# Will this change to a Trainium2 kernel pass its check?

The kernel runs 3 model parts in a row (gptneo, yuan, nllbd) on the 8 cores of one Trainium2 chip. It is written with Tile and Bass and kept as a source tree under src/, which a build step joins into one file. The check builds it, runs it in the instruction-level simulator with the race detector on, and compares the outputs with a reference. The source before the change passes.

## The change

~~~diff
--- a/src/common/arena.py
+++ b/src/common/arena.py
@@ -22,7 +22,9 @@
         ("p0", [128, 128], F32), ("p1", [128, 128], F32), ("pn", [128, 256], BF16), ("pt", [128, 256], BF16),
         ("pd", [128, 8, 256], BF16),
     )),
-    (E, 8192, (("y1_all", [128, 16, 70], F32),)),
+    (E, 8192, (
+        ("all_x1", [128, 8, 70], F32), ("parts_z", [128, 8, 128], BF16), ("all_z", [128, 8, 128], BF16),
+    )),
     (E + 8192, 16384, (("spread", [128, 8, 1024], BF16),)),
     (D, 24576, (("pick", [8, 8, 128], BF16), ("causal", [128, 128], BF16))),
     (E + 8192, 16384, (
@@ -40,20 +42,21 @@
         ("p3", [128, 2, 384], BF16), ("inv3", [128, 2, 128], BF16), ("pt3", [128, 2, 384], BF16),
         ("shift3", [128, 2], F32), ("tot3", [128, 2], F32), ("mixt3", [128, 128], BF16), ("mixtc", [128, 128], BF16),
         ("own_x2", [128, 128], F32), ("msg_x2", [128, 70], F32), ("msg_x3", [128, 70], F32),
-        ("own_x3", [128, 128], F32), ("x_own3", [128, 64], F32), ("hidt3", [128, 512], BF16),
-        ("part3", [128, 8, 128], BF16), ("y2", [128, 128], BF16),
+        ("own_x3", [128, 128], F32), ("hidt3", [128, 512], BF16),
+        ("part3", [128, 8, 128], BF16), ("y2", [128, 128], BF16), ("z", [128, 128], BF16),
     )),
     (E + 24576, END - E - 24576, (
         ("ident", [128, 128], BF16), ("perm", [128, 128], BF16), ("unperm", [128, 128], BF16), ("ones", [1, 128], BF16),
         ("mhalf", [128, 1], F32), ("spare", [128, 1], F32), ("own8", [128, 8], F32),
         ("gb", [128, 32], F32), ("b_down", [1, 256], BF16), ("g_next", [1, 256], BF16), ("g_next32", [128, 2], F32),
         ("stats", [128, 4, 6], F32), ("mv", [128, 2], F32), ("rstd", [128, 1], F32), ("y0", [128, 256], BF16),
-        ("msg0", [128, 129], F32), ("msgs0", [128, 8, 129], F32), ("y0_all", [128, 8, 256], BF16),
-        ("w_o", [128, 16, 256], BF16), ("turns", [1, 192], BF16), ("cos", [128, 128], F32), ("sin", [128, 64], F32),
+        ("msg0", [128, 129], F32), ("msgs0", [128, 8, 129], F32), ("y0_all", [128, 2, 1024], BF16),
+        ("w_o", [128, 2, 2048], BF16), ("turns", [1, 192], BF16), ("cos", [128, 128], F32), ("sin", [128, 64], F32),
         ("ms", [128, 1], F32), ("rs", [128, 1], F32), ("rsq", [128, 1], F32), ("q16", [128, 256], BF16),
         ("v16", [128, 256], BF16), ("s_new", [128, 2], F32), ("p_new", [128, 2], F32), ("shift", [128, 2], F32),
         ("sum", [128, 2], F32), ("tot", [128, 2], F32), ("diag0", [128, 128], BF16), ("diag1", [128, 128], BF16),
-        ("mixt", [128, 256], BF16), ("mixes", [128, 8, 256], BF16), ("y1", [128, 2, 70], F32),
+        ("mixt", [128, 256], BF16), ("part_x", [128, 8, 128], BF16), ("part_z", [128, 8, 128], BF16),
+        ("parts_x", [128, 8, 128], BF16), ("msg_x1", [128, 70], F32),
         ("gb3f", [128, 6, 8], F32), ("own3t", [128, 6], F32), ("up3t", [128, 4], F32), ("kct", [128, 384], BF16),
         ("vc", [128, 384], BF16), ("own3", [6, 128], BF16), ("cols3", [3, 128], BF16), ("up3", [4, 128], BF16),
     )),
--- a/src/common/banks.py
+++ b/src/common/banks.py
@@ -12,11 +12,13 @@
     "qt": (2,),
     "scores": (0, 1),
     "mix": (2,),
-    "y1": (3,),
+    "out": (6, 7, 0, 1),
+    "x": (3,),
     "turn3": (6, 7),
     "proj": (0, 1, 2),
     "scores_own": (3, 0),
     "weights": (6, 7),
+    "z": (3,),
     "mix3": (1,),
     "mem": (6, 7),
     "merge": (4,),
--- a/src/common/exchange.py
+++ b/src/common/exchange.py
@@ -2,6 +2,8 @@
 SENT = 16
 def gather(k, out, src, sem):
     k.pool.remote_dma_broadcast_einops(out, src, k.sem[sem], k.sem["sent"], repeat="R p c -> S p R c")
+def gather_halves(k, out, src, sem):
+    k.pool.remote_dma_broadcast_einops(out, src, k.sem[sem], k.sem["sent"], repeat="R p h c -> S p h R c")
 def gather_rows(k, out, src, sem):
     pattern = "R (j t) c -> S (R j) t c"
     k.pool.remote_dma_broadcast_einops(out, src, k.sem[sem], k.sem["sent"], repeat=pattern, sizes={"t": 8})
--- a/src/common/pe.py
+++ b/src/common/pe.py
@@ -7,7 +7,7 @@
         mm = k.pe.transpose(bank[:, n * 128 : n * 128 + 128], tile, k.at["ident"][:, :])
     return mm
 def warm(k, count):
-    rhs = k.at["w_o"][:, 0:2, :].rearrange("p t n -> p (t n)")
+    rhs = k.at["w_o"][:, 0, 0:512]
     for _ in range(count):
         k.pe.matmul(k.psum["awake"][0][:, :], k.at["ident"][:, :], rhs)
 
--- /dev/null
+++ b/src/common/reduce.py
@@ -0,0 +1,6 @@
+from src.common import exchange, pe
+def total(k, out, extra, unit, parts, arrived):
+    pe.chain(k, out, extra, stop=False)
+    k.pe.wait_ge(k.sem[arrived], exchange.ALL)
+    return pe.chain(k, out, [(unit, parts[:, r, :]) for r in range(8)], start=False)
+
--- a/src/gptneo/config.py
+++ b/src/gptneo/config.py
@@ -1,6 +1,5 @@
 WIDTH, HIDDEN, TOKENS = 2048, 8192, 128
 OWN = HIDDEN // 8
-COLS = WIDTH // 8
 EPS = 1e-05
 X_LOADS = 0
 UP_LOADS = 1
@@ -10,6 +9,5 @@
     "gptneo_w_up": (None, ("core_a", "core_b", "hbm")),
     "gptneo_b_up": (("core_a", "core_b", "hbm"),),
     "gptneo_w_down": (("core_a", "core_b", "hbm"), None),
-    "gptneo_b_down": (("core_a", "core_b", "hbm"),),
 }
 
--- a/src/gptneo/down.py
+++ b/src/gptneo/down.py
@@ -16,9 +16,9 @@
                 mm.then_inc(sem["down_pe"], 1)
     for n in range(4):
         engine, done = ((k.act, sem["down_act"]), (k.dve, sem["down_dve"]))[n % 2]
-        out = at["part"][:, 2 * n : 2 * n + 2, :].rearrange("p a c -> p (a c)")
+        out = at["part"][:, n % 2 * 4 : n % 2 * 4 + 4, n // 2 * 128 : n // 2 * 128 + 128]
         engine.wait_ge(sem["down_pe"], n + 1)
-        evac.copy(k, engine, out, k.psum["down1"][n][:, :]).then_inc(done, 1)
+        evac.copy(k, engine, out, k.psum["down1"][n][:, :].rearrange("p (s c) -> p s c", s=4)).then_inc(done, 1)
     k.pool.wait_ge(sem["down_act"], 2)
     k.pool.wait_ge(sem["down_dve"], 2)
     exchange.scatter(k, at["parts"][:, :, :], at["part"][:, :, :], "got_parts")
--- a/src/gptneo/finish.py
+++ b/src/gptneo/finish.py
@@ -1,14 +1,12 @@
-from src.common import exchange
+from src.common import exchange, reduce
 from src.common.names import ACT, BF16, OP
+from src.gptneo.load import OWN
 def emit(k):
     at, sem = k.at, k.sem
     acc = k.psum["y0"][0][:, 0:256]
-    k.pe.wait_ge(sem["x_own"], 16)
-    k.pe.matmul(acc, at["perm"][:, :], at["x_own"][:, :], start=True, stop=False)
-    k.pe.matmul(acc, at["ones"][:, :], at["b_down"][:, :], start=False, stop=False)
-    k.pe.wait_ge(sem["got_parts"], exchange.ALL)
-    for r in range(8):
-        mm = k.pe.matmul(acc, at["perm"][:, :], at["parts"][:, r, :], start=False, stop=r == 7)
+    k.pe.wait_ge(sem["own"], 16 * OWN)
+    extra = [(at["perm"][:, :], at["x_own"][:, :]), (at["ones"][:, :], at["b_down"][:, :])]
+    mm = reduce.total(k, acc, extra, at["perm"][:, :], at["parts"], "got_parts")
     mm.then_inc(sem["sum_pe"], 1)
     k.dve.wait_ge(sem["sum_pe"], 1)
     k.dve.tensor_copy(at["y0"][:, :], acc).then_inc(sem["sum_dve"], 1)
--- a/src/gptneo/load.py
+++ b/src/gptneo/load.py
@@ -1,6 +1,5 @@
 from concourse import bass
-from src.gptneo import config
-SMALL = 3
+SMALL = 1
 def up(k):
     w = k.ins["gptneo_w_up"][:, :].rearrange("(t p) n -> p t n", p=128)
     out = [(k.at["x"][:, :], k.ins["gptneo_x"][:, :], None)]
@@ -15,13 +14,13 @@
         (k.at["gb_rows"][16:32, :], b.rearrange("(t p) -> t p", p=128)),
     ]
 def small(k):
-    return [
-        (k.at["b_up"][:, :], k.ins["gptneo_b_up"][:].unsqueeze(0)),
-        (k.at["b_down"][:, :], k.ins["gptneo_b_down"][:].unsqueeze(0)),
-        (k.at["g_next"][:, :], k.ins["yuan_g_a"][:].unsqueeze(0)),
-    ]
+    return [(k.at["b_up"][:, :], k.ins["gptneo_b_up"][:].unsqueeze(0))]
+OWN = 6
 def own_columns(k):
     k.core = k.pool.partition_id()
-    cols = bass.ds(k.core * config.COLS, config.COLS)
-    k.pool.dma_start(k.at["x_own"][:, :], k.ins["gptneo_x"][:, cols]).then_inc(k.sem["x_own"], 16)
+    rows = [(n, k.ins[source][:].unsqueeze(0)) for n, source in (("b_down", "gptneo_b_down"), ("g_next", "yuan_g_a"))]
+    for half in range(2):
+        cols, place = bass.ds(k.core * 128 + 1024 * half, 128), slice(128 * half, 128 * half + 128)
+        for n, src in [("x_own", k.ins["gptneo_x"][:, :]), *rows]:
+            k.pool.dma_start(k.at[n][:, place], src[:, cols]).then_inc(k.sem["own"], 16)
 
--- a/src/gptneo/plan.py
+++ b/src/gptneo/plan.py
@@ -1,5 +1,5 @@
 SEMAPHORES = (
-    "rows", "small", "x_own",
+    "rows", "small", "own",
     "n1_dve", "n1_pe", "n1_act",
     "up_pe", "up_act",
     "down_pe", "down_act", "down_dve",
--- a/src/nllbd/finish.py
+++ b/src/nllbd/finish.py
@@ -1,13 +1,11 @@
-from src.common import bias, exchange, pe
+from src.common import bias, exchange, pe, reduce
 from src.common.names import OP
 def emit(k):
     at, sem = k.at, k.sem
     acc = k.psum["y2"][0][:, 0:128]
-    pe.chain(k, acc, [bias.along_columns(k, at["cols3"], 2, slice(0, 128))], stop=False)
+    extra = [bias.along_columns(k, at["cols3"], 2, slice(0, 128))]
     pe.warm(k, 7)
-    k.pe.wait_ge(sem["got_parts3"], exchange.ALL)
-    pairs = [(at["ident"][:, :], at["parts3"][:, r, :]) for r in range(8)]
-    pe.chain(k, acc, pairs, start=False).then_inc(sem["fin_pe"], 1)
+    reduce.total(k, acc, extra, at["ident"][:, :], at["parts3"], "got_parts3").then_inc(sem["fin_pe"], 1)
     k.dve.wait_ge(sem["fin_pe"], 1)
     k.dve.tensor_tensor(at["y2"][:, :], acc, at["own_x3"][:, :], OP.add).then_inc(sem["fin_dve"], 1)
     k.pool.wait_ge(sem["fin_dve"], 1)
--- a/src/nllbd/load.py
+++ b/src/nllbd/load.py
@@ -1,4 +1,3 @@
-from concourse import bass
 from src.nllbd import config
 def small(k):
     vec = lambda n: k.ins[f"nllbd_{n}"][:]
@@ -24,7 +23,4 @@
     up, down = tiles(k, "w_up"), k.ins["nllbd_w_down"][:, :].rearrange("(t p) n -> p t n", p=128)
     loads = out(k, "w_co", ("got_x2", 16)) + [(k.at["w_up3"][:, t : t + 4, :], up[:, t : t + 4, :], None) for t in (0, 4)]
     return loads + [(k.at["w_down3"][:, t : t + 2, :], down[:, t : t + 2, :], None) for t in (0, 2)]
-def own_columns(k):
-    words = k.at["y1_all"][:, :, :].rearrange("p n c -> p (n c)")
-    k.pool.dma_start(k.at["x_own3"][:, :], words[:, bass.ds(k.core * 70, 64)]).then_inc(k.sem["own3"], 16)
 
--- a/src/nllbd/merge.py
+++ b/src/nllbd/merge.py
@@ -6,8 +6,7 @@
     at, sem, acc, i = k.at, k.sem, k.psum["merge"][0][:, 0:128], config.O_LOADS[u]
     pairs = [bias.along_columns(k, at["cols3"], u, slice(0, 128))]
     if u == 0:
-        k.pe.wait_ge(sem["own3"], 16)
-        pairs.append((at["ident"][:, :], at["x_own3"][:, :].bitcast(BF16)))
+        pairs.append((at["ident"][:, :], at["msg_x1"][:, 0:64].bitcast(BF16)))
     pe.chain(k, acc, pairs, stop=False)
     k.pe.wait_ge(sem[f"ring{i % RING}"], LOAD * (i // RING + 1))
     k.pe.wait_ge(sem[arrived], exchange.ALL)
--- a/src/nllbd/plan.py
+++ b/src/nllbd/plan.py
@@ -1,5 +1,5 @@
 SEMAPHORES = (
-    "small3", "own3",
+    "small3",
     "pick", "causal",
     "ln", "ln_pe", "ln_act", "ln_dve",
     "proj_pe", "proj_act", "proj_dve",
@@ -8,13 +8,13 @@
     "merge_pe", "merge",
     "mlp_pe", "mlp_act", "mlp_dve", "fin_pe", "fin_dve",
     "got_mix3", "got_x2", "got_mixc", "got_x3", "got_parts3", "got_y2",
-    "att_done", "att_sent", "y2_here", "mlp_done",
+    "att_done", "att_sent", "z_here", "y2_here", "mlp_done",
 )
 SHARED = "ident", "mhalf", "w_o", "pick", "gb3f", "cols3", "own_x2"
 NORM = "h3", "ht3", "mv3", "rstd3"
 ATTENTION = (
-    "y1_all", "own3t", "causal", "kct", "vc", "w_att", "qkt", "qct", "v3", "p3", "inv3", "pt3", "shift3", "tot3", "mixt3",
-    "mixes3", "x_own3", "msg_x2", "all_x2", "w_o3", "mem", "memt", "w_ck", "w_cv",
+    "all_x1", "msg_x1", "unperm", "part_z", "parts_z", "own3t", "causal", "kct", "vc", "w_att", "qkt", "qct", "v3", "p3", "inv3", "pt3", "shift3", "tot3", "mixt3",
+    "mixes3", "msg_x2", "all_x2", "w_o3", "mem", "memt", "w_ck", "w_cv",
 )
 MLP = (
     "up3t", "mixesc", "own_x3", "msg_x3", "all_x3", "hidt3", "part3", "y2", "parts3",
@@ -26,7 +26,8 @@
     banks = [b[:, :] for b in k.bank]
     return {
         (k.sem["att_done"], 1): whole(k, (*SHARED, *NORM, *ATTENTION)) + banks,
-        (k.sem["att_sent"], 1): whole(k, ("mixtc", "mixesc")),
+        (k.sem["att_sent"], 1): whole(k, ("mixtc", "mixesc", "y0", "z")),
+        (k.sem["z_here"], 1): whole(k, ("all_z",)),
     }
 def mlp_done(k):
     rest = whole(k, (*SHARED, *NORM, *MLP)) + [b[:, :] for b in k.bank]
--- a/src/schedule.py
+++ b/src/schedule.py
@@ -7,7 +7,7 @@
 from src.nllbd import load as nllbd_load
 from src.nllbd import norm as nllbd_norm
 from src.nllbd import vectors as nllbd_vectors
-from src.yuan import keys, output, project, rotate, scores, soft, values, vectors
+from src.yuan import keys, output, partial, project, rotate, scores, soft, values, vectors
 from src.yuan import config as yuan
 from src.yuan import load as yuan_load
 def gptneo_layer(k):
@@ -18,7 +18,7 @@
     stream.feed(k, 0, load.up(k) + load.down(k))
     stream.feed(k, yuan.KEY_LOADS[0], keys_values[:12], ahead=4)
     stream.feed(k, yuan.W_LOADS, w_qk, ahead=4)
-    stream.feed(k, yuan.KEY_LOADS[12], keys_values[12:])
+    stream.feed(k, yuan.KEY_LOADS[12], keys_values[12:] + yuan_load.w_o(k))
     stream.feed(k, nllbd.ATT_LOADS, [load for i in range(3) for load in nllbd_load.projection(k, i)])
     consts.make(k)
     k.act.wait_ge(k.sem["boot"], consts.BOOT)
@@ -44,8 +44,8 @@
     rotate.emit(k)
     bias.make(k)
     consts.causal(k, nllbd.NEG)
-    stream.batch(k, "w_o", yuan_load.w_o(k), k.pool)
-    exchange.gather(k, k.at["y0_all"][:, :, :], k.at["y0"][:, :], "got_y0")
+    halves = k.at["y0_all"][:, :, :].rearrange("p h (r c) -> p h r c", r=8)
+    exchange.gather_halves(k, halves, k.at["y0"][:, :].rearrange("p (h c) -> p h c", h=2), "got_y0")
     first = yuan.EARLY[1]
     for n in range(32):
         if first + n < 32:
@@ -53,13 +53,14 @@
         scores.emit(k, n)
     soft.emit(k)
     values.emit(k)
-    output.emit(k)
+    partial.emit(k)
+    output.hand_over(k)
 def attention(k):
     at, sem = k.at, k.sem
     stream.feed(k, nllbd.ATT_LOADS + 3, nllbd_load.attention(k))
-    nllbd_load.own_columns(k)
     k.pe.wait_ge(sem["causal"], 2)
-    nllbd_norm.emit(k, 0, at["y1_all"], "got_y1")
+    nllbd_norm.emit(k, 0, at["all_x1"], "got_x1")
+    output.scatter_rest(k)
     nllbd_project.own(k)
     k.pe.wait_ge(sem["proj_act"], 2)
     k.pe.wait_ge(sem["proj_dve"], 1)
@@ -68,8 +69,9 @@
         at["mixt3"][:, :], at["mixes3"][:, :, :], "got_mix3",
     )
     memory.turn(k)
-    pe.warm(k, 2)
+    output.rest(k)
     merge.emit(k, 0, at["mixes3"], "got_mix3")
+    output.gather_rest(k)
     memory.keys(k)
     pe.warm(k, 2)
     k.pe.wait_ge(sem["got_x2"], exchange.ALL)
@@ -85,8 +87,11 @@
     )
     pe.warm(k, 8)
     k.dve.nop().then_inc(sem["att_done"], 1)
-    k.pool.wait_ge(sem["sent"], 8 * exchange.SENT)
+    k.pool.wait_ge(sem["sent"], 10 * exchange.SENT)
     k.pool.nop().then_inc(sem["att_sent"], 1)
+    k.act.wait_ge(sem["got_z"], exchange.ALL)
+    k.act.clobber_nop([k.act.lower_ap(at["all_z"][:, :, :])])
+    k.act.nop().then_inc(sem["z_here"], 1)
 def mlp_half(k):
     at, sem = k.at, k.sem
     stream.feed(k, nllbd.O_LOADS[1], nllbd_load.mlp(k))
@@ -100,7 +105,7 @@
     k.sp.wait_ge(sem["got_y2"], exchange.ALL)
     k.sp.clobber_nop([k.sp.lower_ap(at["y2_all"][:, :, :])])
     k.sp.nop().then_inc(sem["y2_here"], 1)
-    k.pool.wait_ge(sem["sent"], 11 * exchange.SENT)
+    k.pool.wait_ge(sem["sent"], 13 * exchange.SENT)
     k.pool.nop().then_inc(sem["mlp_done"], 1)
 def run(k):
     with k.tc.tile_critical(name="gptneo_yuan", no_gpsimd_drain=True):
@@ -108,14 +113,16 @@
         yuan_layer(k)
         pe.warm(k, 10)
         k.pool.wait_ge(k.sem["sent"], 5 * exchange.SENT)
-        for name in ("y0", "y1"):
-            k.sp.wait_ge(k.sem["got_" + name], exchange.ALL)
-            k.sp.clobber_nop([k.sp.lower_ap(k.at[name + "_all"][:, :, :])])
+        for arrived, name in (("got_y0", "y0_all"), ("got_x1", "all_x1")):
+            k.sp.wait_ge(k.sem[arrived], exchange.ALL)
+            k.sp.clobber_nop([k.sp.lower_ap(k.at[name][:, :, :])])
     with k.tc.tile_critical(name="attention", done=plan.attention_done(k)):
         attention(k)
     for f in range(4):
         k.sp.dma_start(k.outs[0][f::4, :], k.flat("y0_all")[32 * f : 32 * f + 32, :])
-    k.sp.dma_start(k.outs[1][:, :].rearrange("p (n c) -> p n c", n=16), k.at["y1_all"][:, :, 0:64].bitcast(BF16))
+    x = k.at["all_x1"][:, :, 0:64].bitcast(BF16)
+    k.sp.dma_start(k.outs[1][:, 0:1024].rearrange("p (r c) -> p r c", r=8), x)
+    k.act.dma_start(k.outs[1][:, 1024:2048], k.flat("all_z"))
     k.tc.no_sync_barrier()
     with k.tc.tile_critical(sync_engine=DVE, name="mlp", done=plan.mlp_done(k)):
         mlp_half(k)
--- a/src/yuan/config.py
+++ b/src/yuan/config.py
@@ -1,20 +1,19 @@
 from src.gptneo.config import END_LOADS
 WIDTH, HEADS, DEPTH, PAST = 2048, 2, 128, 128
-COLS = WIDTH // 8
 EPS, SCALE = 1e-06, 0.088388348
 EARLY = 14, 24
-KEY_LOADS = (*range(END_LOADS, END_LOADS + 12), *range(END_LOADS + 16, END_LOADS + 20))
+KEY_LOADS = (*range(END_LOADS, END_LOADS + 12), *range(END_LOADS + 20, END_LOADS + 24))
 W_LOADS = END_LOADS + 12
-VALUE_LOADS = END_LOADS + 20
-LAST_LOADS = END_LOADS + 36
+VALUE_LOADS = END_LOADS + 24
+O_LOADS = END_LOADS + 40
+LAST_LOADS = END_LOADS + 42
 EIGHT = ("core_a", "core_b", "hbm")
 SHARDS = {
-    "yuan_g_a": (EIGHT,),
     "yuan_w_q": (None, EIGHT),
     "yuan_w_k": (None, EIGHT),
     "yuan_w_v": (None, EIGHT),
     "yuan_k_past": (None, EIGHT, None, None),
     "yuan_v_past": (None, EIGHT, None, None),
-    "yuan_w_o": (None, EIGHT),
+    "yuan_w_o": (EIGHT, None),
 }
 
--- a/src/yuan/load.py
+++ b/src/yuan/load.py
@@ -1,8 +1,9 @@
 def blocks(past):
     return past[:, :, :, :].rearrange("(g f) h (p r) e -> (f h p) g (r e)", f=4, r=8)
 def projection(k, c):
-    src = k.ins["yuan_w_" + "qkv"[c]][:, :].rearrange("(r p i) n -> p r (i n)", p=128, i=2)
-    return [(k.at["w_qkv"][:, c, r : r + 4, :], src[:, r : r + 4, :]) for r in (0, 4)]
+    src = k.ins["yuan_w_" + "qkv"[c]][:, :].rearrange("(a r q i) n -> a q r (i n)", a=2, q=64, i=2)
+    place = k.at["w_qkv"][:, c, :, :]
+    return [(place[64 * a : 64 * a + 64, r : r + 4, :], src[a, :, r : r + 4, :]) for r in (0, 4) for a in (0, 1)]
 def keys(k):
     past, gates = blocks(k.ins["yuan_k_past"]), {0: ("up_pe", 2), 16: ("down_pe", 4)}
     return [(k.at["kv"][:, n : n + 2, :], past[:, n : n + 2, :], gates.get(n)) for n in range(0, 32, 2)]
@@ -13,6 +14,6 @@
     cos, sin = k.ins["yuan_cos"][0:1, :], k.ins["yuan_sin"][0:1, :]
     return [(k.at["turns"][:, 64 * i : 64 * i + 64], src) for i, src in enumerate((cos, cos, sin))]
 def w_o(k):
-    src = k.ins["yuan_w_o"][:, :].rearrange("(t p) n -> p t n", p=128)
-    return [(k.at["w_o"][:, t : t + 4, :], src[:, t : t + 4, :]) for t in (0, 4, 8, 12)]
+    src = k.ins["yuan_w_o"][:, :].rearrange("(h p) n -> p h n", h=2)
+    return [(k.at["w_o"][:, h, :], src[:, h, :], None) for h in range(2)]
 
--- a/src/yuan/output.py
+++ b/src/yuan/output.py
@@ -1,27 +1,28 @@
-from src.common import exchange, pe
-from src.common.names import ACT, BF16
-def emit(k):
-    at, sem = k.at, k.sem
-    k.pool.wait_ge(sem["mix_act"], 1)
-    exchange.gather(k, at["mixes"][:, :, :], at["mixt"][:, :], "got_mix")
-    k.pe.wait_ge(sem["w_o"], 16 * 4)
-    k.pe.wait_ge(sem["qkv_act"], 1)
-    acc = k.psum["y1"][0][:, 0:256]
-    k.pe.matmul(acc, at["unperm"][:, :], at["y0"][:, :], start=True, stop=False)
+from src.common import evac, exchange, pe, reduce
+from src.common.names import BF16
+def hand_over(k):
+    at, sem, acc = k.at, k.sem, k.psum["x"][0][:, 0:128]
     pe.warm(k, 8)
-    k.pe.wait_ge(sem["got_mix"], exchange.ALL)
-    for t in range(16):
-        mm = k.pe.matmul(
-            acc, at["mixes"][:, t // 2, t % 2 * 128 : t % 2 * 128 + 128], at["w_o"][:, t, :], start=False, stop=t == 15
-        )
-    mm.then_inc(sem["o_pe"], 1)
-    k.act.wait_ge(sem["o_pe"], 1)
-    y1 = at["y1"][:, :, 0:64].bitcast(BF16)
-    k.act.activation(y1, acc.rearrange("p (n c) -> p n c", n=2), ACT.Copy).then_inc(sem["o_act"], 1)
-    k.dve.wait_ge(sem["o_act"], 1)
-    for n in range(2):
-        k.dve.bn_stats(at["y1"][:, n, 64:70], y1[:, n, :]).then_inc(sem["o_act"], 1)
-    k.pool.wait_ge(sem["o_act"], 3)
-    flat = [at[name][:, :, :].rearrange("p n c -> p (n c)") for name in ("y1_all", "y1")]
-    exchange.gather(k, flat[0].rearrange("p (r c) -> p r c", r=8), flat[1], "got_y1")
+    extra = [(at["unperm"][:, :], at["y0"][:, 0:128])]
+    reduce.total(k, acc, extra, at["ident"][:, :], at["parts_x"], "got_parts_x").then_inc(sem["x_pe"], 1)
+    x = at["msg_x1"][:, 0:64].bitcast(BF16)
+    k.dve.wait_ge(sem["x_pe"], 1)
+    evac.copy(k, k.dve, x, acc).then_inc(sem["x_dve"], 1)
+    k.dve.wait_ge(sem["x_dve"], 1)
+    k.dve.bn_stats(at["msg_x1"][:, 64:70], x).then_inc(sem["x_dve"], 1)
+    k.pool.wait_ge(sem["x_dve"], 2)
+    exchange.gather(k, at["all_x1"][:, :, :], at["msg_x1"][:, :], "got_x1")
+def scatter_rest(k):
+    k.pool.wait_ge(k.sem["o_act"], 2)
+    k.pool.wait_ge(k.sem["o_dve"], 2)
+    exchange.scatter(k, k.at["parts_z"][:, :, :], k.at["part_z"][:, :, :], "got_parts_z")
+def rest(k):
+    at, sem, acc = k.at, k.sem, k.psum["z"][0][:, 0:128]
+    extra = [(at["unperm"][:, :], at["y0"][:, 128:256])]
+    reduce.total(k, acc, extra, at["ident"][:, :], at["parts_z"], "got_parts_z").then_inc(sem["z_pe"], 1)
+    k.act.wait_ge(sem["z_pe"], 1)
+    evac.copy(k, k.act, at["z"][:, :], acc).then_inc(sem["z_act"], 1)
+def gather_rest(k):
+    k.pool.wait_ge(k.sem["z_act"], 1)
+    exchange.gather(k, k.at["all_z"][:, :, :], k.at["z"][:, :], "got_z")
 
--- /dev/null
+++ b/src/yuan/partial.py
@@ -0,0 +1,22 @@
+from src.common import evac, exchange
+from src.common.names import LOAD, RING
+from src.yuan import config
+def emit(k):
+    at, sem = k.at, k.sem
+    for i in (config.O_LOADS, config.O_LOADS + 1):
+        k.pe.wait_ge(sem[f"ring{i % RING}"], LOAD * (i // RING + 1))
+    k.pe.wait_ge(sem["mix_act"], 1)
+    for n, bank in enumerate(k.psum["out"]):
+        for h in range(2):
+            mix, w = at["mixt"][:, h * 128 : h * 128 + 128], at["w_o"][:, h, n * 512 : n * 512 + 512]
+            mm = k.pe.matmul(bank[:, :], mix, w, start=h == 0, stop=h == 1)
+        mm.then_inc(sem["o_pe"], 1)
+    for n, bank in enumerate(k.psum["out"]):
+        engine, done = ((k.act, sem["o_act"]), (k.dve, sem["o_dve"]))[n % 2]
+        out = k.flat(("part_x", "part_z")[n // 2])[:, n % 2 * 512 : n % 2 * 512 + 512]
+        engine.wait_ge(sem["o_pe"], n + 1)
+        evac.copy(k, engine, out, bank[:, :]).then_inc(done, 1)
+    k.pool.wait_ge(sem["o_act"], 1)
+    k.pool.wait_ge(sem["o_dve"], 1)
+    exchange.scatter(k, at["parts_x"][:, :, :], at["part_x"][:, :, :], "got_parts_x")
+
--- a/src/yuan/plan.py
+++ b/src/yuan/plan.py
@@ -1,10 +1,11 @@
 SEMAPHORES = (
-    "cos", "w_v", "w_o",
+    "cos", "w_v",
     "kt_pe", "kt_act", "kt_dve",
     "rms", "qkv_pe", "qkv_act",
     "rot_dve", "qt_pe",
     "sc_pe", "soft_dve", "soft_act",
-    "pv_pe", "mix_act", "o_pe", "o_act",
-    "got_mix", "got_y1",
+    "pv_pe", "mix_act",
+    "o_pe", "o_act", "o_dve", "x_pe", "x_dve", "z_pe", "z_act",
+    "got_parts_x", "got_x1", "got_parts_z", "got_z",
 )
 
--- a/src/yuan/project.py
+++ b/src/yuan/project.py
@@ -17,11 +17,11 @@
     for t in range(16):
         xt = at["msgs0"][:, t // 2, t % 2 * 64 : t % 2 * 64 + 64].bitcast(BF16)
         for c in range(3):
-            i = config.W_LOADS + 2 * c + t // 8
             if t % 8 == 0 and c == 2:
-                k.pe.wait_ge(sem["w_v"], 16 * 2)
+                k.pe.wait_ge(sem["w_v"], 16 * 4)
             elif t % 8 == 0:
-                k.pe.wait_ge(sem[f"ring{i % RING}"], LOAD * (i // RING + 1))
+                for i in range(config.W_LOADS + 4 * c + t // 4, config.W_LOADS + 4 * c + t // 4 + 2):
+                    k.pe.wait_ge(sem[f"ring{i % RING}"], LOAD * (i // RING + 1))
             w = at["w_qkv"][:, c, t // 2, t % 2 * 256 : t % 2 * 256 + 256]
             mm = k.pe.matmul(k.psum["qkv"][c][:, 0:256], xt, w, start=t == 0, stop=t == 15)
             if t == 15:
--- a/src/yuan/vectors.py
+++ b/src/yuan/vectors.py
@@ -1,8 +1,8 @@
 from src.common import vectors
-from src.gptneo.load import SMALL
+from src.gptneo.load import OWN
 def emit(k):
     at, sem = k.at, k.sem
-    k.pe.wait_ge(sem["small"], 16 * SMALL)
+    k.pe.wait_ge(sem["own"], 16 * OWN)
     k.pe.wait_ge(sem["cos"], 48)
     k.pe.wait_ge(sem["down_act"], 2)
     vectors.spread(k, k.psum["turns"][0][:, 0:192], at["turns"][:, :])
~~~

## Review

Nothing has been looked at yet beyond the change itself, which moves the yuan output to a split reduction over parts_x and parts_z. Which regions do all_x1, parts_z, all_z and the other new names share bytes with in src/common/arena.py?

~~~text
$ cat -n src/common/arena.py | sed -n '1,71p'
1	from math import prod
2	from src.common.names import BF16, F32
3	BASE, END = 16512, 229344
4	A = BASE
5	B = A + 65536
6	D = B + 65536
7	E = D + 24576
8	LANES = (
9	    (A, 65536, (("w_up", [128, 16, 1024], BF16), ("w_down", [128, 8, 2048], BF16))),
10	    (B, 2048, (("gb3", [6, 1024], BF16),)),
11	    (B + 32768, 1024, (("gb_rows", [32, 128], BF16), ("x_own", [128, 256], BF16))),
12	    (B + 40960, 24576, (
13	        ("x", [128, 2048], BF16), ("h", [128, 2048], BF16), ("ht", [128, 16, 128], BF16), ("hidt", [128, 8, 128], BF16),
14	        ("part", [128, 8, 256], BF16), ("parts", [128, 8, 256], BF16), ("b_up", [1, 1024], BF16),
15	    )),
16	    (B + 40960, 512, (("y0sq", [128, 256], BF16),)),
17	    (A, 65536, (("kv", [128, 32, 1024], BF16),)),
18	    (B, 65536, (("kt", [128, 32, 1024], BF16),)),
19	    (D, 24576, (("w_qkv", [128, 3, 8, 512], BF16),)),
20	    (E, 8192, tuple((f"turn{i}", [128, 256], F32) for i in (1, 2, 3, 4))),
21	    (E, 8192, (
22	        ("p0", [128, 128], F32), ("p1", [128, 128], F32), ("pn", [128, 256], BF16), ("pt", [128, 256], BF16),
23	        ("pd", [128, 8, 256], BF16),
24	    )),
25	    (E, 8192, (("y1_all", [128, 16, 70], F32),)),
26	    (E + 8192, 16384, (("spread", [128, 8, 1024], BF16),)),
27	    (D, 24576, (("pick", [8, 8, 128], BF16), ("causal", [128, 128], BF16))),
28	    (E + 8192, 16384, (
29	        ("mixes3", [128, 8, 128], BF16), ("mixesc", [128, 8, 128], BF16), ("parts3", [128, 8, 128], BF16),
30	        ("all_x2", [128, 8, 70], F32), ("all_x3", [128, 8, 70], F32), ("y2_all", [128, 8, 128], BF16),
31	    )),
32	    (B, 65536, (
33	        ("w_att", [128, 4, 8, 128], BF16), ("w_o3", [128, 8, 128], BF16), ("w_co3", [128, 8, 128], BF16),
34	        ("w_up3", [128, 8, 512], BF16), ("w_down3", [128, 4, 1024], BF16),
35	    )),
36	    (A, 65536, (
37	        ("mem", [128, 3, 1024], BF16), ("memt", [128, 8, 384], BF16), ("w_ck", [128, 8, 128], BF16),
38	        ("w_cv", [128, 8, 128], BF16), ("h3", [128, 1024], BF16), ("ht3", [128, 8, 128], BF16), ("mv3", [128, 2], F32),
39	        ("rstd3", [128, 1], F32), ("qkt", [128, 256], BF16), ("qct", [128, 128], BF16), ("v3", [128, 128], BF16),
40	        ("p3", [128, 2, 384], BF16), ("inv3", [128, 2, 128], BF16), ("pt3", [128, 2, 384], BF16),
41	        ("shift3", [128, 2], F32), ("tot3", [128, 2], F32), ("mixt3", [128, 128], BF16), ("mixtc", [128, 128], BF16),
42	        ("own_x2", [128, 128], F32), ("msg_x2", [128, 70], F32), ("msg_x3", [128, 70], F32),
43	        ("own_x3", [128, 128], F32), ("x_own3", [128, 64], F32), ("hidt3", [128, 512], BF16),
44	        ("part3", [128, 8, 128], BF16), ("y2", [128, 128], BF16),
45	    )),
46	    (E + 24576, END - E - 24576, (
47	        ("ident", [128, 128], BF16), ("perm", [128, 128], BF16), ("unperm", [128, 128], BF16), ("ones", [1, 128], BF16),
48	        ("mhalf", [128, 1], F32), ("spare", [128, 1], F32), ("own8", [128, 8], F32),
49	        ("gb", [128, 32], F32), ("b_down", [1, 256], BF16), ("g_next", [1, 256], BF16), ("g_next32", [128, 2], F32),
50	        ("stats", [128, 4, 6], F32), ("mv", [128, 2], F32), ("rstd", [128, 1], F32), ("y0", [128, 256], BF16),
51	        ("msg0", [128, 129], F32), ("msgs0", [128, 8, 129], F32), ("y0_all", [128, 8, 256], BF16),
52	        ("w_o", [128, 16, 256], BF16), ("turns", [1, 192], BF16), ("cos", [128, 128], F32), ("sin", [128, 64], F32),
53	        ("ms", [128, 1], F32), ("rs", [128, 1], F32), ("rsq", [128, 1], F32), ("q16", [128, 256], BF16),
54	        ("v16", [128, 256], BF16), ("s_new", [128, 2], F32), ("p_new", [128, 2], F32), ("shift", [128, 2], F32),
55	        ("sum", [128, 2], F32), ("tot", [128, 2], F32), ("diag0", [128, 128], BF16), ("diag1", [128, 128], BF16),
56	        ("mixt", [128, 256], BF16), ("mixes", [128, 8, 256], BF16), ("y1", [128, 2, 70], F32),
57	        ("gb3f", [128, 6, 8], F32), ("own3t", [128, 6], F32), ("up3t", [128, 4], F32), ("kct", [128, 384], BF16),
58	        ("vc", [128, 384], BF16), ("own3", [6, 128], BF16), ("cols3", [3, 128], BF16), ("up3", [4, 128], BF16),
59	    )),
60	)
61	def spots():
62	    out = {}
63	    for base, room, tensors in LANES:
64	        at = base
65	        for name, shape, dtype in tensors:
66	            out[name] = (at, shape, dtype)
67	            at += -(-prod(shape[1:]) * (4 if dtype == F32 else 2) // 32) * 32
68	        assert at <= base + room, (tensors[0][0], at - base, room)
69	    return out
70	def place(nc, name, offset, shape, dtype):
71	    return nc.alloc_sbuf_tensor_at(name, shape, dtype, offset=offset)
~~~

The order of all parts is in src/schedule.py. In which order do the engines meet the feeds, exchanges and sections in the unchanged schedule?

~~~text
$ cat -n src/schedule.py | sed -n '1,80p'
1	from src.common import bias, consts, exchange, pe, stream
2	from src.common.names import ACT, BF16, DVE
3	from src.gptneo import down, finish, load, norm, up
4	from src.nllbd import attend, memory, merge, mlp, plan, project as nllbd_project
5	from src.nllbd import config as nllbd
6	from src.nllbd import finish as nllbd_finish
7	from src.nllbd import load as nllbd_load
8	from src.nllbd import norm as nllbd_norm
9	from src.nllbd import vectors as nllbd_vectors
10	from src.yuan import keys, output, project, rotate, scores, soft, values, vectors
11	from src.yuan import config as yuan
12	from src.yuan import load as yuan_load
13	def gptneo_layer(k):
14	    stream.batch(k, "rows", load.rows(k), k.act)
15	    stream.batch(k, "small", load.small(k), k.act)
16	    keys_values = yuan_load.keys(k) + yuan_load.values(k)
17	    w_qk = [(*pair, None) for c in range(2) for pair in yuan_load.projection(k, c)]
18	    stream.feed(k, 0, load.up(k) + load.down(k))
19	    stream.feed(k, yuan.KEY_LOADS[0], keys_values[:12], ahead=4)
20	    stream.feed(k, yuan.W_LOADS, w_qk, ahead=4)
21	    stream.feed(k, yuan.KEY_LOADS[12], keys_values[12:])
22	    stream.feed(k, nllbd.ATT_LOADS, [load for i in range(3) for load in nllbd_load.projection(k, i)])
23	    consts.make(k)
24	    k.act.wait_ge(k.sem["boot"], consts.BOOT)
25	    consts.table(k, ACT.Gelu_apprx_tanh)
26	    norm.emit(k)
27	    stream.batch(k, "cos", yuan_load.small(k), k.pool)
28	    stream.batch(k, "small3", nllbd_load.small(k), k.pool)
29	    load.own_columns(k)
30	    consts.later(k)
31	    up.emit(k)
32	    consts.table(k, ACT.Exp)
33	    down.emit(k)
34	    stream.batch(k, "w_v", yuan_load.projection(k, 2), k.act)
35	    vectors.emit(k)
36	    nllbd_vectors.emit(k)
37	    for n in range(yuan.EARLY[0]):
38	        keys.emit(k, n)
39	    finish.emit(k)
40	    for n in range(yuan.EARLY[0], yuan.EARLY[1]):
41	        keys.emit(k, n)
42	def yuan_layer(k):
43	    project.emit(k)
44	    rotate.emit(k)
45	    bias.make(k)
46	    consts.causal(k, nllbd.NEG)
47	    stream.batch(k, "w_o", yuan_load.w_o(k), k.pool)
48	    exchange.gather(k, k.at["y0_all"][:, :, :], k.at["y0"][:, :], "got_y0")
49	    first = yuan.EARLY[1]
50	    for n in range(32):
51	        if first + n < 32:
52	            keys.emit(k, first + n)
53	        scores.emit(k, n)
54	    soft.emit(k)
55	    values.emit(k)
56	    output.emit(k)
57	def attention(k):
58	    at, sem = k.at, k.sem
59	    stream.feed(k, nllbd.ATT_LOADS + 3, nllbd_load.attention(k))
60	    nllbd_load.own_columns(k)
61	    k.pe.wait_ge(sem["causal"], 2)
62	    nllbd_norm.emit(k, 0, at["y1_all"], "got_y1")
63	    nllbd_project.own(k)
64	    k.pe.wait_ge(sem["proj_act"], 2)
65	    k.pe.wait_ge(sem["proj_dve"], 1)
66	    attend.emit(
67	        k, 0, at["qkt"][:, 0:128], at["qkt"][:, 128:256], [at["v3"]], nllbd_vectors.own(k, "b_v"),
68	        at["mixt3"][:, :], at["mixes3"][:, :, :], "got_mix3",
69	    )
70	    memory.turn(k)
71	    pe.warm(k, 2)
72	    merge.emit(k, 0, at["mixes3"], "got_mix3")
73	    memory.keys(k)
74	    pe.warm(k, 2)
75	    k.pe.wait_ge(sem["got_x2"], exchange.ALL)
76	    memory.values(k)
77	    nllbd_norm.emit(k, 1, at["all_x2"], "got_x2")
78	    nllbd_project.cross(k)
79	    k.pe.wait_ge(sem["proj_act"], 3)
80	    k.pe.wait_ge(sem["mem_act"], 4)
~~~

The schedule puts the yuan output between values.emit (line 55) and the attention section. The arena puts all_x1, parts_z and all_z over the lane at E where p0, p1, pn, pt and pd sit. Which tensors hold banks 0, 1, 3, 6 and 7 around the new accumulators?

~~~text
$ cat -n src/common/banks.py | sed -n '1,30p'
1	PLAN = {
2	    "gain1": (4,),
3	    "turn1": (0, 1, 2, 3),
4	    "hid1": (4, 5),
5	    "down1": (0, 1, 2, 3),
6	    "turns": (2,),
7	    "columns": (3,),
8	    "y0": (0,),
9	    "y0t": (1,),
10	    "keys": (4, 5, 6, 7),
11	    "qkv": (3, 0, 1),
12	    "qt": (2,),
13	    "scores": (0, 1),
14	    "mix": (2,),
15	    "y1": (3,),
16	    "turn3": (6, 7),
17	    "proj": (0, 1, 2),
18	    "scores_own": (3, 0),
19	    "weights": (6, 7),
20	    "mix3": (1,),
21	    "mem": (6, 7),
22	    "merge": (4,),
23	    "mem_keys": (2,),
24	    "mem_values": (0,),
25	    "scores_mem": (3, 2),
26	    "hid3": (0, 1),
27	    "down3": (2, 3),
28	    "y2": (6,),
29	    "awake": (5,),
30	}
~~~

The banks file gives scores (0, 1), qkv (3, 0, 1), keys (4, 5, 6, 7), turn3 (6, 7), scores_own (3, 0), scores_mem (3, 2). How do finish.emit's last lines build y0, the transposed message and the exchange that the changed column order relies on?

~~~text
$ cat -n src/gptneo/finish.py | sed -n '1,34p'
1	from src.common import exchange
2	from src.common.names import ACT, BF16, OP
3	def emit(k):
4	    at, sem = k.at, k.sem
5	    acc = k.psum["y0"][0][:, 0:256]
6	    k.pe.wait_ge(sem["x_own"], 16)
7	    k.pe.matmul(acc, at["perm"][:, :], at["x_own"][:, :], start=True, stop=False)
8	    k.pe.matmul(acc, at["ones"][:, :], at["b_down"][:, :], start=False, stop=False)
9	    k.pe.wait_ge(sem["got_parts"], exchange.ALL)
10	    for r in range(8):
11	        mm = k.pe.matmul(acc, at["perm"][:, :], at["parts"][:, r, :], start=False, stop=r == 7)
12	    mm.then_inc(sem["sum_pe"], 1)
13	    k.dve.wait_ge(sem["sum_pe"], 1)
14	    k.dve.tensor_copy(at["y0"][:, :], acc).then_inc(sem["sum_dve"], 1)
15	    k.act.wait_ge(sem["sum_dve"], 1)
16	    k.act.activation(
17	        at["y0sq"][:, :], at["y0"][:, :], ACT.Square, accum_out=at["msg0"][:, 128:129]
18	    ).then_inc(sem["sum_act"], 1)
19	    k.pe.wait_ge(sem["sum_dve"], 1)
20	    k.pe.wait_ge(sem["vec_dve"], 3)
21	    for i in range(2):
22	        k.pe.transpose(
23	            k.bf16("y0t")[:, i * 128 : i * 128 + 128], at["y0"][:, i::2], at["ident"][:, :]
24	        ).then_inc(sem["sum_pe"], 1)
25	    k.dve.wait_ge(sem["vec_dve"], 3)
26	    k.dve.wait_ge(sem["sum_pe"], 3)
27	    for i in range(2):
28	        k.dve.tensor_scalar(
29	            at["msg0"][:, i * 64 : i * 64 + 64].bitcast(BF16), k.bf16("y0t")[:, i * 128 : i * 128 + 128],
30	            at["g_next32"][:, i : i + 1], None, op0=OP.mult,
31	        ).then_inc(sem["sum_dve"], 1)
32	    k.pool.wait_ge(sem["sum_act"], 1)
33	    k.pool.wait_ge(sem["sum_dve"], 3)
34	    exchange.gather(k, at["msgs0"][:, :, :], at["msg0"][:, :], "got_y0t")
~~~

In values.py, which engine writes mix_act and what does PE wait for before the mix?

~~~text
$ cat -n src/yuan/values.py | sed -n '1,26p'
1	from src.common import evac
2	from src.common.names import LOAD, RING
3	from src.yuan import config, soft
4	def emit(k):
5	    at, sem = k.at, k.sem
6	    mix = k.psum["mix"][0][:, 0:256].rearrange("p (h g f) -> p g f h", h=2, f=4)
7	    k.pe.wait_ge(sem["soft_dve"], soft.EXPANDED)
8	    for g in range(32):
9	        i = config.VALUE_LOADS + g // 2
10	        k.pe.wait_ge(sem[f"ring{i % RING}"], LOAD * (i // RING + 1))
11	        for r in range(8):
12	            weights = at["pd"][:, :, r * 32 + g].rearrange("p (f h) -> p f h", h=2)
13	            k.pe.matmul(
14	                mix[:, g, :, :], at["kv"][:, g, r * 128 : r * 128 + 128], weights,
15	                start=g == 0 and r == 0, stop=False, skip_group_check=True,
16	            )
17	    k.pe.wait_ge(sem["qkv_act"], 1)
18	    k.pe.wait_ge(sem["soft_dve"], soft.DIAGONAL)
19	    for h in range(2):
20	        mm = k.pe.matmul(
21	            k.psum["mix"][0][:, h * 128 : h * 128 + 128], at["v16"][:, h * 128 : h * 128 + 128], at[f"diag{h}"][:, :],
22	            start=False, stop=h == 1, skip_group_check=True,
23	        )
24	    mm.then_inc(sem["pv_pe"], 1)
25	    k.act.wait_ge(sem["pv_pe"], 1)
26	    evac.copy(k, k.act, at["mixt"][:, :], k.psum["mix"][0][:, 0:256]).then_inc(sem["mix_act"], 1)
~~~

The arena shows parts_z over pd, and the banks file shows scores in banks 0 and 1, which out reuses. Which engines read the scores and write p0, p1 and pn in soft.py, and what do they signal?

~~~text
$ cat -n src/yuan/soft.py | sed -n '1,38p'
1	from src.common import softmax
2	from src.common.names import ACT, OP
3	from src.yuan import rotate
4	EXPANDED, DIAGONAL = 17, 19
5	def emit(k):
6	    at, sem, d, a = k.at, k.sem, k.sem["soft_dve"], k.sem["soft_act"]
7	    col = lambda name, h: at[name][:, h : h + 1]
8	    scores = [bank[:, 0:128] for bank in k.psum["scores"]]
9	    k.dve.wait_ge(sem["rot_dve"], rotate.SCORE)
10	    for h in range(2):
11	        k.dve.wait_ge(sem["sc_pe"], h + 1)
12	        softmax.shift(k, col("shift", h), scores[h], d)
13	    for h in range(2):
14	        k.dve.wait_ge(d, h + 1)
15	        k.dve.tensor_scalar(col("shift", h), col("s_new", h), -1.0, col("shift", h), op0=OP.mult, op1=OP.min).then_inc(d, 1)
16	    for h in range(2):
17	        k.act.wait_ge(d, h + 3)
18	        softmax.exp(k, at[f"p{h}"][:, :], scores[h], col("shift", h), col("sum", h), a)
19	        k.act.activation(col("p_new", h), col("s_new", h), ACT.Exp, bias=col("shift", h)).then_inc(a, 1)
20	    k.dve.wait_ge(a, 4)
21	    k.dve.tensor_tensor(at["tot"][:, :], at["sum"][:, :], at["p_new"][:, :], OP.add).then_inc(d, 1)
22	    k.dve.wait_ge(d, 5)
23	    softmax.inverse(k, at["tot"][:, :], d)
24	    k.dve.wait_ge(d, 6)
25	    for h in range(2):
26	        out = at["pn"][:, :].rearrange("p (r h s) -> p h r s", r=8, h=2)[:, h, :, :]
27	        k.dve.tensor_scalar(
28	            out, at[f"p{h}"][:, :].rearrange("p (r s) -> p r s", r=8), col("tot", h), None, op0=OP.mult
29	        ).then_inc(d, 1)
30	    k.dve.wait_ge(d, 8)
31	    k.dve.transpose(at["pt"][:, :], at["pn"][:, :]).then_inc(d, 1)
32	    k.dve.wait_ge(d, 9)
33	    for c in range(8):
34	        k.dve.tensor_scalar(at["pd"][:, c, :], at["pt"][:, :], at["own8"][:, c : c + 1], None, op0=OP.mult).then_inc(d, 1)
35	    for h in range(2):
36	        k.dve.tensor_scalar(
37	            at[f"diag{h}"][:, :], at["unperm"][:, :], col("p_new", h), col("tot", h), op0=OP.mult, op1=OP.mult
38	        ).then_inc(d, 1)
~~~

The old output waited for qkv_act before writing bank 3 and the new hand_over does not. Who reads qkv bank 3 in rotate.py and in which engine order does that stand before mix_act?

~~~text
$ cat -n src/yuan/rotate.py | sed -n '1,43p'
1	from src.common.names import OP
2	SPREAD, SCORE = 9, 13
3	def products(k, bank, rs, t1, t2):
4	    at, d = k.at, k.sem["rot_dve"]
5	    x = bank[:, 0:256].rearrange("p (h t e) -> p h t e", h=2, t=2)
6	    heads = bank[:, 0:256].rearrange("p (h e) -> p h e", h=2)
7	    cos = at["cos"][:, :].unsqueeze(1).broadcast_to([128, 2, 128])
8	    sin = at["sin"][:, :].unsqueeze(1).broadcast_to([128, 2, 64])
9	    k.dve.scalar_tensor_tensor(t1, heads, rs, cos, OP.mult, OP.mult).then_inc(d, 1)
10	    k.dve.scalar_tensor_tensor(t2[:, :, 0, :], x[:, :, 1, :], rs, sin, OP.mult, OP.mult).then_inc(d, 1)
11	    k.dve.scalar_tensor_tensor(t2[:, :, 1, :], x[:, :, 0, :], rs, sin, OP.mult, OP.mult).then_inc(d, 1)
12	def halves(k, out, t1, t2):
13	    d = k.sem["rot_dve"]
14	    k.dve.tensor_tensor(out[:, :, 0, :], t1[:, :, 0, :], t2[:, :, 0, :], OP.subtract).then_inc(d, 1)
15	    k.dve.tensor_tensor(out[:, :, 1, :], t1[:, :, 1, :], t2[:, :, 1, :], OP.add).then_inc(d, 1)
16	def emit(k):
17	    at, sem, d = k.at, k.sem, k.sem["rot_dve"]
18	    split = lambda name: at[name][:, :].rearrange("p (h t e) -> p h t e", h=2, t=2)
19	    k.dve.wait_ge(sem["vec_dve"], 3)
20	    k.dve.wait_ge(sem["rms"], 4)
21	    k.dve.wait_ge(sem["qkv_pe"], 1)
22	    products(k, k.psum["qkv"][0], at["rsq"][:, 0:1], at["turn1"][:, :].rearrange("p (h e) -> p h e", h=2), split("turn2"))
23	    k.dve.wait_ge(d, 3)
24	    halves(k, split("q16"), split("turn1"), split("turn2"))
25	    k.pe.wait_ge(d, 5)
26	    for h in range(2):
27	        k.pe.transpose(
28	            k.bf16("qt")[:, h * 128 : h * 128 + 128], at["q16"][:, h * 128 : h * 128 + 128], at["ident"][:, :]
29	        ).then_inc(sem["qt_pe"], 1)
30	    k.dve.wait_ge(sem["qkv_pe"], 2)
31	    products(k, k.psum["qkv"][1], at["rs"][:, 0:1], at["turn3"][:, :].rearrange("p (h e) -> p h e", h=2), split("turn4"))
32	    k.dve.wait_ge(sem["qt_pe"], 2)
33	    k.dve.wait_ge(sem["spread"], 1)
34	    windows = k.bf16("qt")[:, 0:256].rearrange("p (w m) -> p w m", m=32)
35	    k.dve.tensor_copy(at["spread"][:, :, 0::33], windows).then_inc(d, 1)
36	    k.dve.wait_ge(d, 8)
37	    halves(k, split("turn1"), split("turn3"), split("turn4"))
38	    k.dve.wait_ge(d, 11)
39	    k.dve.tensor_tensor(at["turn2"][:, :], at["q16"][:, :], at["turn1"][:, :], OP.mult).then_inc(d, 1)
40	    k.dve.wait_ge(d, 12)
41	    k.dve.tensor_reduce(
42	        at["s_new"][:, :], at["turn2"][:, :].rearrange("p (h e) -> p h e", h=2), axis=k.x_axis, op=OP.add
43	    ).then_inc(d, 1)
~~~

The change feeds all_x1 into nllbd_norm and lets scatter_rest follow it on Pool. What does norm.py wait for, on which engines, and when do PE and ACT come to touch banks 6, 7, 0 and 1?

~~~text
$ cat -n src/nllbd/norm.py | sed -n '1,26p'
1	from src.common import evac, exchange, norms, pe
2	from src.common.names import BF16
3	from src.nllbd import config
4	CHAIN = 5
5	ORDER = 0, 4, 1, 5, 2, 6, 3, 7
6	def emit(k, u, rows, arrived):
7	    at, sem, done = k.at, k.sem, CHAIN * u
8	    k.dve.wait_ge(sem[arrived], exchange.ALL)
9	    k.dve.bn_aggr(at["mv3"][:, :], rows[:, 0:8, 64:70]).then_inc(sem["ln"], 1)
10	    norms.rstd(k, at["rstd3"][:, :], at["mv3"][:, 1:2], config.EPS, sem["ln"], done + 1)
11	    pieces = [rows[:, 4 * n : 4 * n + 4, 0:64].bitcast(BF16) for n in range(2)]
12	    norms.centre(k, at["h3"], pieces, at["mv3"], at["rstd3"][:, 0:1], sem["ln"], done + 3)
13	    pe.warm(k, (7, 0, 7)[u])
14	    k.pe.wait_ge(sem["ln"], done + 5)
15	    for part in range(2):
16	        tiles = [at["h3"][:, t::8] for t in range(4 * part, 4 * part + 4)]
17	        pe.transposes(k, k.bf16("turn3", part), tiles).then_inc(sem["ln_pe"], 1)
18	    for t in range(8):
19	        engine, ready = ((k.act, sem["ln_act"]), (k.dve, sem["ln_dve"]))[t // 4]
20	        if t % 4 == 0:
21	            engine.wait_ge(sem["ln_pe"], 2 * u + t // 4 + 1)
22	        tile = k.bf16("turn3", t // 4)[:, t % 4 * 128 : t % 4 * 128 + 128]
23	        gain, bias = at["gb3f"][:, 2 * u, t : t + 1], at["gb3f"][:, 2 * u + 1, t : t + 1]
24	        evac.affine(k, engine, at["ht3"][:, t, :], tile, gain, bias).then_inc(ready, 1)
25	def wait_tile(k, u, t):
26	    k.pe.wait_ge(k.sem["ln_act" if t < 4 else "ln_dve"], 4 * u + t % 4 + 1)
~~~

The schedule runs nllbd_project.own after the norm, with banks 0 to 2, two of which out uses. Which waits stand on PE before it writes bank 0 and bank 1?

~~~text
$ cat -n src/nllbd/project.py | sed -n '1,31p'
1	from src.common import evac
2	from src.common.names import LOAD, RING
3	from src.nllbd import config, norm, vectors
4	def own(k):
5	    at, sem = k.at, k.sem
6	    for i in range(config.ATT_LOADS, config.ATT_LOADS + 3):
7	        k.pe.wait_ge(sem[f"ring{i % RING}"], LOAD * (i // RING + 1))
8	    for n, t in enumerate(norm.ORDER):
9	        norm.wait_tile(k, 0, t)
10	        w, h = at["w_att"], at["ht3"][:, t, :]
11	        for c, (lhst, rhs) in enumerate(((w[:, 0, t, :], h), (w[:, 1, t, :], h), (h, w[:, 2, t, :]))):
12	            mm = k.pe.matmul(k.psum["proj"][c][:, 0:128], lhst, rhs, start=n == 0, stop=n == 7)
13	            if n == 7:
14	                mm.then_inc(sem["proj_pe"], 1)
15	    q, kt, v = (bank[:, 0:128] for bank in k.psum["proj"])
16	    k.act.wait_ge(sem["proj_pe"], 1)
17	    evac.affine(k, k.act, at["qkt"][:, 0:128], q, config.SCALE, vectors.own(k, "b_q")).then_inc(sem["proj_act"], 1)
18	    k.dve.wait_ge(sem["proj_pe"], 2)
19	    evac.plus(k, k.dve, at["qkt"][:, 128:256], kt, vectors.own(k, "b_k")).then_inc(sem["proj_dve"], 1)
20	    k.act.wait_ge(sem["proj_pe"], 3)
21	    evac.copy(k, k.act, at["v3"][:, :], v).then_inc(sem["proj_act"], 1)
22	def cross(k):
23	    at, sem, i = k.at, k.sem, config.ATT_LOADS + 3
24	    k.pe.wait_ge(sem[f"ring{i % RING}"], LOAD * (i // RING + 1))
25	    for n, t in enumerate(norm.ORDER):
26	        norm.wait_tile(k, 1, t)
27	        mm = k.pe.matmul(k.psum["proj"][0][:, 0:128], at["w_att"][:, 3, t, :], at["ht3"][:, t, :], start=n == 0, stop=n == 7)
28	    mm.then_inc(sem["proj_pe"], 1)
29	    k.act.wait_ge(sem["proj_pe"], 4)
30	    q = k.psum["proj"][0][:, 0:128]
31	    evac.affine(k, k.act, at["qct"][:, :], q, config.SCALE, vectors.own(k, "b_cq")).then_inc(sem["proj_act"], 1)
~~~

The banks file gives scores_own (3, 0) and scores_mem (3, 2), both sharing bank 3 with the new z. Which engines read those score banks, and which waits in attend.py order PE against them?

~~~text
$ cat -n src/nllbd/attend.py | sed -n '1,44p'
1	from src.common import evac, exchange, pe, softmax
2	def emit(k, u, qt, kt, values, bias, mixt, mixes, arrived):
3	    at, sem, keys = k.at, k.sem, kt.shape[1]
4	    d, a, p0, d0, a0 = sem["at_dve"], sem["at_act"], 6 * u, 8 * u, 3 * u
5	    banks = k.psum["scores_mem" if u else "scores_own"]
6	    for h in range(2):
7	        rows, out = slice(64 * h, 64 * h + 64), banks[h][:, 0:keys]
8	        mm = pe.chain(k, out, [(qt[rows, :], kt[rows, :])], stop=u == 1, tile_position=(64 * h, 0))
9	        if u == 0:
10	            mm = pe.chain(k, out, [(at["ident"][:, :], at["causal"][:, :])], start=False)
11	        mm.then_inc(sem["at_pe"], 1)
12	    pe.warm(k, 3 + u)
13	    for h in range(2):
14	        shift, tot, scores = at["shift3"][:, h : h + 1], at["tot3"][:, h : h + 1], banks[h][:, 0:keys]
15	        k.dve.wait_ge(sem["at_pe"], p0 + h + 1)
16	        softmax.shift(k, shift, scores, d)
17	        k.act.wait_ge(d, d0 + h + 1)
18	        softmax.exp(k, at["p3"][:, h, 0:keys], scores, shift, tot, a)
19	    for h in range(2):
20	        tot = at["tot3"][:, h : h + 1]
21	        k.dve.wait_ge(a, a0 + h + 1)
22	        softmax.inverse(k, tot, d)
23	        k.dve.wait_ge(d, d0 + 2 * h + 3)
24	        softmax.diagonal(k, at["inv3"][:, h, :], at["ident"][:, :], tot, d)
25	        k.pe.wait_ge(d, d0 + 2 * h + 4)
26	        for j in range(keys // 128):
27	            tile = k.psum["weights"][h][:, j * 128 : j * 128 + 128]
28	            mm = k.pe.matmul(tile, at["p3"][:, h, j * 128 : j * 128 + 128], at["inv3"][:, h, :])
29	        mm.then_inc(sem["at_pe"], 1)
30	    k.act.wait_ge(sem["at_pe"], p0 + 3)
31	    evac.copy(k, k.act, at["pt3"][:, 0, 0:keys], k.psum["weights"][0][:, 0:keys]).then_inc(a, 1)
32	    k.dve.wait_ge(sem["at_pe"], p0 + 4)
33	    evac.copy(k, k.dve, at["pt3"][:, 1, 0:keys], k.psum["weights"][1][:, 0:keys]).then_inc(d, 1)
34	    for h in range(2):
35	        if h == 0:
36	            k.pe.wait_ge(a, a0 + 3)
37	        else:
38	            k.pe.wait_ge(d, d0 + 7)
39	        pairs = [(v[:, 64 * h : 64 * h + 64], at["pt3"][:, h, j * 128 : j * 128 + 128]) for j, v in enumerate(values)]
40	        pe.chain(k, k.psum["mix3"][0][64 * h : 64 * h + 64, 0:128], pairs, tile_position=(0, 64 * h)).then_inc(sem["at_pe"], 1)
41	    k.dve.wait_ge(sem["at_pe"], p0 + 6)
42	    evac.plus(k, k.dve, mixt, k.psum["mix3"][0][:, 0:128], bias).then_inc(d, 1)
43	    k.pool.wait_ge(d, d0 + 8)
44	    exchange.gather_rows(k, mixes, mixt, arrived)
~~~

The schedule from line 80 on holds the section ends, the sent counts and the output stores. In which order do the stores, barrier and mlp section follow, and which of them wait for sent?

~~~text
$ cat -n src/schedule.py | sed -n '78,122p'
78	    nllbd_project.cross(k)
79	    k.pe.wait_ge(sem["proj_act"], 3)
80	    k.pe.wait_ge(sem["mem_act"], 4)
81	    vc = [at["vc"][:, j * 128 : j * 128 + 128] for j in range(3)]
82	    attend.emit(
83	        k, 1, at["qct"][:, :], at["kct"][:, :], vc, nllbd_vectors.own(k, "b_cv"), at["mixtc"][:, :], at["mixesc"][:, :, :],
84	        "got_mixc",
85	    )
86	    pe.warm(k, 8)
87	    k.dve.nop().then_inc(sem["att_done"], 1)
88	    k.pool.wait_ge(sem["sent"], 8 * exchange.SENT)
89	    k.pool.nop().then_inc(sem["att_sent"], 1)
90	def mlp_half(k):
91	    at, sem = k.at, k.sem
92	    stream.feed(k, nllbd.O_LOADS[1], nllbd_load.mlp(k))
93	    merge.emit(k, 1, at["mixesc"], "got_mixc")
94	    pe.warm(k, 8)
95	    k.pe.wait_ge(sem["got_x3"], exchange.ALL)
96	    nllbd_norm.emit(k, 2, at["all_x3"], "got_x3")
97	    mlp.up(k)
98	    mlp.down(k)
99	    nllbd_finish.emit(k)
100	    k.sp.wait_ge(sem["got_y2"], exchange.ALL)
101	    k.sp.clobber_nop([k.sp.lower_ap(at["y2_all"][:, :, :])])
102	    k.sp.nop().then_inc(sem["y2_here"], 1)
103	    k.pool.wait_ge(sem["sent"], 11 * exchange.SENT)
104	    k.pool.nop().then_inc(sem["mlp_done"], 1)
105	def run(k):
106	    with k.tc.tile_critical(name="gptneo_yuan", no_gpsimd_drain=True):
107	        gptneo_layer(k)
108	        yuan_layer(k)
109	        pe.warm(k, 10)
110	        k.pool.wait_ge(k.sem["sent"], 5 * exchange.SENT)
111	        for name in ("y0", "y1"):
112	            k.sp.wait_ge(k.sem["got_" + name], exchange.ALL)
113	            k.sp.clobber_nop([k.sp.lower_ap(k.at[name + "_all"][:, :, :])])
114	    with k.tc.tile_critical(name="attention", done=plan.attention_done(k)):
115	        attention(k)
116	    for f in range(4):
117	        k.sp.dma_start(k.outs[0][f::4, :], k.flat("y0_all")[32 * f : 32 * f + 32, :])
118	    k.sp.dma_start(k.outs[1][:, :].rearrange("p (n c) -> p n c", n=16), k.at["y1_all"][:, :, 0:64].bitcast(BF16))
119	    k.tc.no_sync_barrier()
120	    with k.tc.tile_critical(sync_engine=DVE, name="mlp", done=plan.mlp_done(k)):
121	        mlp_half(k)
122	    k.sp.dma_start(k.outs[2][:, :], k.flat("y2_all"))
~~~

The section ends wait for sent 5, 8 and 11 before the change and 5, 10 and 13 after it. Banks 6 and 7 belong to keys as well as to out. Which lines of src/yuan name kt_act, kt_dve, sc_pe or COLS?

~~~text
$ grep -rnE 'COLS|"kt_|sc_pe|g_next|"small"' src/yuan
src/yuan/soft.py:11:        k.dve.wait_ge(sem["sc_pe"], h + 1)
src/yuan/config.py:3:COLS = WIDTH // 8
src/yuan/plan.py:3:    "kt_pe", "kt_act", "kt_dve",
src/yuan/plan.py:6:    "sc_pe", "soft_dve", "soft_act",
src/yuan/vectors.py:5:    k.pe.wait_ge(sem["small"], 16 * SMALL)
src/yuan/vectors.py:10:        mm = vectors.columns(k, k.psum["turns"][0][:, 192 + i : 193 + i], at["g_next"], 2, i)
src/yuan/vectors.py:15:    k.dve.tensor_copy(at["g_next32"][:, :], k.psum["turns"][0][:, 192:194]).then_inc(sem["vec_dve"], 1)
src/yuan/scores.py:7:    k.pe.wait_ge(sem["kt_dve" if n % 2 else "kt_act"], n // 2 + 1)
src/yuan/scores.py:17:            mm.then_inc(sem["sc_pe"], 1)
src/yuan/load.py:11:    return [(k.at["kv"][:, n : n + 2, :], past[:, n : n + 2, :], ("kt_pe", n + 2)) for n in range(0, 32, 2)]
src/yuan/keys.py:8:        k.pe.wait_ge(sem["kt_dve" if n % 2 else "kt_act"], n // 2 - 1)
src/yuan/keys.py:10:    pe.transposes(k, bank, tiles).then_inc(sem["kt_pe"], 1)
src/yuan/keys.py:13:    engine, done = ((k.act, sem["kt_act"]), (k.dve, sem["kt_dve"]))[n % 2]
src/yuan/keys.py:14:    engine.wait_ge(sem["kt_pe"], n + 1)
~~~

The grep answered it: scores.py line 7 makes PE wait for both key evacuations, so banks 6 and 7 are free before out. COLS in src/yuan has the line in config.py alone. The dynamic column arithmetic in own_columns stays unread. Does the check on the changed kernel accept it?

## Verdict

1. The change reduces row-sharded w_o partials through two scatters, x first and z during attention; columns become two 128-wide halves per core.
2. Lane E: all_x1, parts_z and all_z overlie p0, p1, pn, pt and pd. PE reads pd before pv_pe, ACT then gives mix_act (values.py 24-26), and partial waits for it before the scatter. The x gather needs got_parts_x from all cores and scatter_rest follows it on Pool, so peers write after those reads.
3. Banks: scores.py line 7 covers keys in 6 and 7; mix_act follows the ACT score reads (soft.py 18); PE waited for rot_dve 5 (rotate.py 25) before x takes bank 3. In attention, got_x1 and the ln waits cover out and x. The z accumulation follows attend.py line 25; its ACT copy precedes proj_act 3, which PE awaits before scores_mem.
4. Ring: w_o takes loads O_LOADS and O_LOADS + 1, after the values, and partial waits for both; the warm in hand_over follows partial.
5. sent: five exchanges, then five (parts_z, mix3, x2, z, mixc), then three, giving 5, 10, 13.
6. Columns: a, r, q, i rows match y0[:, i::2].
7. Open: the dynamic slices, likely harmless. The heaviest risk is step 2, which those lines close.

Forecast: passes.

## The check

~~~text
tile_stack_gptneo_yuan_nllbd.py: 47 modules, 1214 lines
Relative error of output 0 in the simulator: 2.730e-03
Relative error of output 1 in the simulator: 4.044e-03
Relative error of output 2 in the simulator: 6.658e-03
1 passed
~~~

## What the pass rests on

The check accepted the kernel with relative errors 2.730e-03, 4.044e-03 and 6.658e-03. The order before the x partials rests on mix_act, which stands before the reads of mixt and before the scatter that lets peers write lane E. On which lines of src/ is mix_act given and awaited, and where is mixt named?

~~~text
$ grep -rnE 'mix_act|"mixt"' src
src/common/arena.py:58:        ("mixt", [128, 256], BF16), ("part_x", [128, 8, 128], BF16), ("part_z", [128, 8, 128], BF16),
src/yuan/partial.py:8:    k.pe.wait_ge(sem["mix_act"], 1)
src/yuan/partial.py:11:            mix, w = at["mixt"][:, h * 128 : h * 128 + 128], at["w_o"][:, h, n * 512 : n * 512 + 512]
src/yuan/values.py:26:    evac.copy(k, k.act, at["mixt"][:, :], k.psum["mix"][0][:, 0:256]).then_inc(sem["mix_act"], 1)
src/yuan/plan.py:7:    "pv_pe", "mix_act",
~~~

The grep showed that mix_act is given by the ACT copy at values.py line 26 and awaited once in src/, on PE at partial.py line 8, just before the matmuls that read mixt. Those lines are the complete list. Does the check refuse the kernel once that one wait is taken away, and with which message?

The wait at partial.py line 8 is the one place in src/ where an engine waits for mix_act, which the ACT copy at values.py line 26 gives once mixt holds the normalised mix. Both the x and the z partials start from mixt, and through the scatter it also orders the peers' writes to lane E. Without it PE goes on from the last mix matmul, past the two ring waits, to the w_o matmuls and should read mixt before or while ACT writes it, with nothing ordering the two.

~~~diff
--- a/src/yuan/partial.py
+++ b/src/yuan/partial.py
@@ -5,7 +5,6 @@
     at, sem = k.at, k.sem
     for i in (config.O_LOADS, config.O_LOADS + 1):
         k.pe.wait_ge(sem[f"ring{i % RING}"], LOAD * (i // RING + 1))
-    k.pe.wait_ge(sem["mix_act"], 1)
     for n, bank in enumerate(k.psum["out"]):
         for h in range(2):
             mix, w = at["mixt"][:, h * 128 : h * 128 + 128], at["w_o"][:, h, n * 512 : n * 512 + 512]
~~~

The build likely succeeds and the simulated run then stops in the yuan part on mixt, either as an uninitialized read by PE or as a RaceCondition between the ACT copy and the PE matmul.

~~~text
tile_stack_gptneo_yuan_nllbd.py: 47 modules, 1213 lines
E   concourse.bass_interp.WorkerFailure: Worker process crashed during simulation: 1 (exit code 1), 2 (exit code 1), 3 (exit code 1), 4 (exit code 1), 5 (exit code 1), 6 (exit code 1), 7 (exit code 1), 8 (exit code 1)
E   Worker 1 raised RuntimeError: Attempt to read data for sbuf tensor timed_kernel/mixt_196 (id: 109) accessed memory that's uninitialized [len(self.mem_ids) = 121]
E   caused by RuntimeError: in instruction I-1859: OpDebugInfo(OpDebugInfoData { op_name: None, tensorizer_id: None, filename: Some("tile_stack_gptneo_yuan_nllbd.py"), lineno: Some(865), bass_funcname: Some("yuan_partial__emit"), kernel_name: Some("test_tile_stack_gptneo_yuan_nllbd:timed_kernel"), 
E   (The other workers' errors are in this exception's `raised`, and on stderr.)
1 failed
~~~

## Why

The changed kernel passed. In partial.py, PE waits at line 8 for mix_act, which the ACT copy at values.py line 26 gives when mixt is written; the w_o matmuls then read mixt, and their sums feed the scatters into parts_x and parts_z. With that wait removed, all eight workers crashed, and worker 1 reported an uninitialized read of mixt in yuan_partial__emit. This bears out the order for mixt alone. The runs do not isolate the reuse of lane E by all_x1, parts_z and all_z, the shared banks, the ring numbering or the sent counts.

Before the change Pool waited for mix_act before gathering mixt, and in the passing version PE waits for it before multiplying mixt; where PE's wait was gone, mixt was read uninitialized.

Read before the verdict: src/common/arena.py:1-71, src/schedule.py:1-80, src/common/banks.py:1-30, src/gptneo/finish.py:1-34, src/yuan/values.py:1-26, src/yuan/soft.py:1-38, src/yuan/rotate.py:1-43, src/nllbd/norm.py:1-26, src/nllbd/project.py:1-31, src/nllbd/attend.py:1-44, src/schedule.py:78-122.
